# Will this change to a Trainium2 kernel pass its check?

The kernel runs 4 model parts in a row (aimv2, gmlpb, mamba370, rnnt) on the 8 cores of one Trainium2 chip. It is written with Tile and Bass and kept as a source tree under src/, which a build step joins into one file. The check builds it, runs it in the instruction-level simulator with the race detector on, and compares the outputs with a reference. The source before the change passes.

## The change

~~~diff
--- a/src/common/consts.py
+++ b/src/common/consts.py
@@ -45,5 +45,7 @@
     _causal(k, "causalf")
     t, g = k["sel"], k.nc.gpsimd
     k.pool.hold(g, k.pool(g.memset(t[:], 0.0)))
-    k.pool(g.affine_select(out=t[:, :, 0:SEQ], in_=t[:, :, 0:SEQ], compare_op=ALU.not_equal, fill=1.0, base=0, pattern=[[-SEQ, STEPS], [-1, SEQ]], channel_multiplier=1))
+    for base in (0, -64):
+        k.pool.hold(g, k.pool(g.affine_select(out=t[:, :, 0:SEQ], in_=t[:, :, 0:SEQ], compare_op=ALU.not_equal, fill=1.0, base=base,
+                                              pattern=[[-SEQ, STEPS], [-1, SEQ]], channel_multiplier=1)))
 
--- a/src/common/pe.py
+++ b/src/common/pe.py
@@ -1,4 +1,6 @@
 from src.common.dims import ALU, BF16
+def mm(k, out, lhsT, rhs, start, stop=False):
+    return k.nc.tensor.matmul(out, lhsT, rhs, start=start, stop=stop, skip_group_check=True)
 def flip(k, bank, src, n, tiles, width=128):
     step = 1024 // tiles
     ps = bank[:].bitcast(BF16).rearrange("p (t n) -> p t n", n=step)
--- a/src/gmlpb/dense_out.py
+++ b/src/gmlpb/dense_out.py
@@ -7,17 +7,17 @@
 def dense_out(k):
     nc, pe, dve = k.nc, k.pe, k.dve
     with section(k, "gmlpb_out"):
-        side, prod, y = k["recv3"][:].rearrange("p c q t -> p (c q) t"), k["prod"], k["y1"]
-        for h in range(2):
-            tiles = slice(8 * h, 8 * h + 8)
-            c = dve(nc.vector.tensor_tensor(prod[:, tiles], side[:, tiles], k["uT"][:, tiles], ALU.mult))
+        prod, y = k["prod"], k["y1"]
+        gate = k["uT"][:].rearrange("p (c q) t -> p q c t", q=2)
+        k.stream.ready(nc.tensor, "wout0", "wout1")
+        for q in range(2):
+            c = dve(nc.vector.tensor_tensor(prod[:, 8 * q:8 * q + 8], k[f"recv3_{q}"][:], gate[:, q], ALU.mult))
             dve.hold(nc.tensor, c)
-            if h == 0:
-                dve.hold(nc.sync, c)
-                k.stream.issue("down12")
-            k.stream.ready(nc.tensor, f"wout{h}")
-            for u in range(8 * h, 8 * h + 8):
-                last = nc.tensor.matmul(k.bank[5][0:ABC, :], prod[:, u, :], k[f"wout{h}"][:, u % 8, :], start=u == 0, stop=False)
+            for core in range(8):
+                u = 2 * core + q
+                nc.tensor.matmul(k.bank[5][0:ABC, :], prod[:, 8 * q + core, :], k[f"wout{u // 8}"][:, u % 8, :], start=u == 0, stop=False)
+        dve.hold(nc.sync, c)
+        k.stream.issue("down12")
         row = slice(96, 97)
         c = pe(nc.tensor.matmul(k.bank[5][0:ABC, :], k["ones"][row, 0:ABC], k["brow"][row, 0:512], start=False, stop=True))
         for h in range(2):
--- a/src/gmlpb/plan.py
+++ b/src/gmlpb/plan.py
@@ -14,11 +14,13 @@
     "ghT": (W + 52000, [128, 4, ABC], BF16),
     "gstats": (W + 52768, [ABC, 32], F32),
     "gv": (W + 52896, [ABC, HALF], F32),
-    "send3": (W + 52896, [ABC, CORES, 2, ABC], BF16),
+    "send3_0": (W + 52896, [ABC, CORES, ABC], BF16),
+    "send3_1": (W + 54432, [ABC, CORES, ABC], BF16),
     "prod": (W + 55968, [ABC, 16, ABC], BF16),
     "gvn": (W + 59040, [ABC, HALF], BF16),
     "uT": (W + 62112, [ABC, 16, ABC], BF16),
     "recv2": (RECV + 2560, [ABC, CORES, 192], BF16),
-    "recv3": (RECV + 5632, [ABC, CORES, 2, ABC], BF16),
+    "recv3_0": (RECV + 5632, [ABC, CORES, ABC], BF16),
+    "recv3_1": (RECV + 7168, [ABC, CORES, ABC], BF16),
 }
 
--- a/src/gmlpb/spatial.py
+++ b/src/gmlpb/spatial.py
@@ -5,7 +5,7 @@
 def spatial(k):
     nc, pe = k.nc, k.pe
     with section(k, "gmlpb_spatial"):
-        recv, wposT, send, one = k["recv2"], k["wposT"], k["send3"], k["ones"]
+        recv, wposT, one = k["recv2"], k["wposT"], k["ones"]
         row = slice(64, 65)
         copied, started = [], False
         for q in range(2):
@@ -21,8 +21,9 @@
                 engine, lane = (nc.vector, k.dve) if th else (nc.scalar, k.act)
                 pe.hold(engine, n)
                 copy = engine.tensor_copy if th else engine.copy
-                copied.append((lane, lane(copy(send[:, 4 * th:4 * th + 4, q, :], ps[0:ABC, 0:384].rearrange("p (c t) -> p c t", c=4)))))
-        finished(k, "send3", copied[2], copied[3])
+                copied.append((lane, lane(copy(k[f"send3_{q}"][:, 4 * th:4 * th + 4, :], ps[0:ABC, 0:384].rearrange("p (c t) -> p c t", c=4)))))
+        for q in range(2):
+            finished(k, f"send3_{q}", copied[2 * q], copied[2 * q + 1])
         for b in range(4):
             finished(k, f"bank{b}", (pe, pe.n), copied[b])
         behind(k)
--- a/src/mamba370/mix.py
+++ b/src/mamba370/mix.py
@@ -46,14 +46,14 @@
                 last = nc.tensor.matmul(out[:, 128 * a + 128:512], k["vd"][:, a, h, :], k[f"lto{i}"][:, lo:lo + cols], start=False, stop=a == 2, skip_group_check=True)
         self.read[h] = k.pe(last)
     def finish(self, f, engine, lane):
-        k, nc, mix, send, zs = self.k, self.k.nc, self.k["mix"], self.k["send5"], self.k["zs"]
+        k, nc, mix, send, zs = self.k, self.k.nc, self.k["mix"], self.k[f"send5_{f}"], self.k["zs"]
         k.pe.hold(nc.vector, self.read[2 * f + 1])
         if f:
             k.pool.hold(nc.vector)
         c = k.dve(nc.vector.scalar_tensor_tensor(mix[:], k["u"][:, f, :], k["skip"][:, f:f + 1], self.acc[f][:], ALU.mult, ALU.add))
         k.dve.hold(engine, c)
         view = lambda t: t.rearrange("p (i c j) -> p c i j", i=STEPS, c=CORES)
-        lane(engine.tensor_tensor(send[:, :, f, 0:A].rearrange("p c (i j) -> p c i j", i=STEPS), view(mix[:, 0:480]), view(zs[:, f, 0:480]), ALU.mult))
+        lane(engine.tensor_tensor(send[:, :, 0:A].rearrange("p c (i j) -> p c i j", i=STEPS), view(mix[:, 0:480]), view(zs[:, f, 0:480]), ALU.mult))
         view = lambda t: t.rearrange("p (c j) -> p c j", c=CORES)
-        return lane(engine.tensor_tensor(send[:, :, f, A:AB], view(mix[:, 480:512]), view(zs[:, f, 480:512]), ALU.mult))
+        return lane(engine.tensor_tensor(send[:, :, A:AB], view(mix[:, 480:512]), view(zs[:, f, 480:512]), ALU.mult))
 
--- a/src/mamba370/own.py
+++ b/src/mamba370/own.py
@@ -14,14 +14,18 @@
     view, c = flip(k, bank, k["hn"][:], AB, 4)
     return flip_out(k, k["send4"][:], view, c)
 def gains_out(k):
-    nc, m, g = k.nc, k["recv5"][:].rearrange("p c f l -> p (c f) l"), column(k, "mamba370_g_o", 16)
-    gained = [k.dve(nc.vector.tensor_tensor(k["mg"][:, q:q + 8], m[:, q:q + 8], g[:, q:q + 8].unsqueeze(2).to_broadcast([128, 8, AB]), ALU.mult)) for q in (0, 8)]
-    return gained, k.act(nc.scalar.activation(k["sq"][:], m, ACT.Square))
+    nc, g = k.nc, column(k, "mamba370_g_o", 16).rearrange("p (c f) -> p f c", f=2)
+    gained, squared = [], []
+    for f in range(2):
+        m = k[f"recv5_{f}"]
+        gained.append(k.dve(nc.vector.tensor_tensor(k["mg"][:, f], m[:], g[:, f].unsqueeze(2).to_broadcast([128, 8, AB]), ALU.mult)))
+        squared.append(k.act(nc.scalar.activation(k["sq"][:, f], m[:], ACT.Square)))
+    return gained, squared
 def sums(k, squared, bank):
     nc, pe, st = k.nc, k.pe, k["mstats"]
     k.act.hold(nc.tensor, squared)
     for q in range(16):
-        last = nc.tensor.matmul(bank[0:AB, 0:1], k["sq"][:, q, :], k["ones"][:, 0:1], start=q == 0, stop=q == 15)
+        last = nc.tensor.matmul(bank[0:AB, 0:1], k["sq"][:, q // 8, q % 8, :], k["ones"][:, 0:1], start=q == 0, stop=q == 15)
     c = pe(last)
     finished(k, "sq", (k.act, squared), (pe, c))
     pe.hold(nc.vector, c)
@@ -32,8 +36,9 @@
     for q in range(16):
         if q % 8 == 0:
             k.dve.hold(nc.tensor, gained[q // 8])
-            k.stream.ready(nc.tensor, f"mwo{n}{q // 8}")
-        last = nc.tensor.matmul(bank[0:AB, :], k["mg"][:, q, :], k[f"mwo{n}{q // 8}"][:, q % 8, :], start=q == 0, stop=q == 15)
+            k.stream.ready(nc.tensor, f"mwo{n}0", f"mwo{n}1")
+        tile = 2 * (q % 8) + q // 8
+        last = nc.tensor.matmul(bank[0:AB, :], k["mg"][:, q // 8, q % 8, :], k[f"mwo{n}{tile // 8}"][:, tile % 8, :], start=q == 0, stop=q == 15)
         if q == 15:
             c = pe(last)
             for h in range(2):
--- a/src/mamba370/plan.py
+++ b/src/mamba370/plan.py
@@ -31,10 +31,12 @@
     **{f"ltd{i}": (W + 61312 + 1024 * i, [128, 4, 128], BF16) for i in range(2)},
     **{f"lto{i}": (W + (63360 if i == 0 else 8192), [128, 768], BF16) for i in range(2)},
     "mix": (W + 6144, [128, T], F32),
-    "send5": (EXTRA + 6144, [128, CORES, 2, AB], BF16),
-    "recv5": (RECV + 12800, [128, CORES, 2, AB], BF16),
-    "mg": (W + 24576, [128, 16, AB], BF16),
-    "sq": (W + 26624, [128, 16, AB], BF16),
+    "send5_0": (EXTRA + 6144, [128, CORES, AB], BF16),
+    "send5_1": (EXTRA + 7168, [128, CORES, AB], BF16),
+    "recv5_0": (RECV + 12800, [128, CORES, AB], BF16),
+    "recv5_1": (RECV + 13824, [128, CORES, AB], BF16),
+    "mg": (W + 24576, [128, 2, CORES, AB], BF16),
+    "sq": (W + 26624, [128, 2, CORES, AB], BF16),
     "y2": (W + 22528, [AB, DIM], BF16),
 }
 
--- a/src/mamba370/sequence.py
+++ b/src/mamba370/sequence.py
@@ -60,7 +60,8 @@
         mix.product(3, vd)
         end = mix.finish(1, nc.vector, k.dve)
         finished(k, ["rrow", "bo", "bmd"], (k.io[0], rows))
-        finished(k, "send5", (k.dve, end), (k.pool, first))
+        finished(k, "send5_0", (k.pool, first))
+        finished(k, "send5_1", (k.dve, end))
         behind(k)
         rest_sums(k, k.bank[0])
 
--- a/src/rnnt/drive.py
+++ b/src/rnnt/drive.py
@@ -1,23 +1,29 @@
 from src.common.dims import A
-from src.common.pe import flip, flip_out
+from src.common.pe import flip, flip_out, mm
 def drive(k, ready):
     nc, pe, act, dve = k.nc, k.pe, k.act, k.dve
     xT, out = k["rxT"], k["drive"]
     dve.hold(nc.tensor, ready)
     view, c = flip(k, k.bank[7], k["y2"][0:A, 0:512], A, 4)
     dve.hold(nc.tensor, flip_out(k, xT[:], view, c))
-    for i, gate in enumerate((0, 2, 1)):
-        ps = k.bank[2 + i]
-        k.stream.ready(nc.tensor, "rin0", "rin1")
-        for kt in range(4):
-            nc.tensor.matmul(ps[0:A, :], xT[:, kt, :], k[f"rin{kt // 2}"][:, kt % 2, gate, :], start=kt == 0, stop=False)
-        c = pe(nc.tensor.matmul(ps[0:A, :], k["ones"][0:1, 0:A], k["rrow"][:, 512 * gate:512 * gate + 512], start=False, stop=True))
-        if i == 1:
+    k.stream.ready(nc.tensor, "rin0", "rin1")
+    for bank, at in ((2, 0), (3, 1)):
+        gates = ((0, 0), (2, 64)) if at == 0 else ((1, 0),)
+        for kt in range(5):
+            for gate, row in gates:
+                ps = k.bank[bank][row:row + A, :]
+                if kt < 4:
+                    last = mm(k, ps, xT[:, kt, :], k[f"rin{kt // 2}"][:, kt % 2, gate, :], kt == 0)
+                else:
+                    last = mm(k, ps, k["ones"][0:1, 0:A], k["rrow"][:, 512 * gate:512 * gate + 512], False, True)
+        c = pe(last)
+        pe.hold(nc.scalar, c)
+        if at == 0:
+            act(nc.scalar.copy(out[0:A, 0, :], k.bank[2][0:A, :]))
             pe.hold(nc.vector, c)
-            dve(nc.vector.tensor_copy(out[:, i, :], ps[0:A, :]))
+            dve(nc.vector.tensor_copy(out[64:64 + A, 0, :], k.bank[2][64:64 + A, :]))
         else:
-            pe.hold(nc.scalar, c)
-            act(nc.scalar.copy(out[:, i, :], ps[0:A, :]))
+            act(nc.scalar.copy(out[0:A, 1, :], k.bank[3][0:A, :]))
     for h in range(2):
         k.stream.release(f"rin{h}", pe, c)
     return [(dve, dve.n), (act, act.n)]
--- a/src/rnnt/last.py
+++ b/src/rnnt/last.py
@@ -12,13 +12,13 @@
         nc.scalar.preload_act_table_set(LN_EXP)
         gained, squared = own.gains_out(k)
         rest_out(k, k.bank[0])
-        k.dve.hold(nc.gpsimd, gained[0])
+        k.dve.hold(nc.gpsimd, gained[1])
         padded = k.pool(nc.gpsimd.memset(k["trC"][:], 0.0))
-        k.dve.hold(nc.sync, gained[0])
+        k.dve.hold(nc.sync, gained[1])
         k.stream.issue("mwo11")
         first = Feed(own.w_out(k, 0, gained, lambda: k.act.hold(nc.vector, scale), k.bank[2]))
         first.take(4)
-        scale = own.sums(k, squared, k.bank[1])
+        scale = own.sums(k, squared[1], k.bank[1])
         nc.scalar.preload_act_table_set(SIGMOID)
         first.drain()
         ready = k.dve.n
--- a/src/rnnt/loop.py
+++ b/src/rnnt/loop.py
@@ -1,9 +1,8 @@
 from src.common.dims import A, ACT, ALU, BF16, SEQ, STEPS
+from src.common.pe import mm
 R, N, Z, TURN = 4, 5, 2, 6
 BACK = ((R, 1), (N, 0), (Z, 2))
-DRIVE = ((R, 0, 0), (N, 1, 128), (Z, 2, 0))
-def mm(k, out, lhsT, rhs, start, stop=False):
-    return k.nc.tensor.matmul(out, lhsT, rhs, start=start, stop=stop, skip_group_check=True)
+DRIVE = ((R, 0, 0, 0), (N, 64, 0, 128), (Z, 0, 1, 0))
 def turn(k, slot, src, ready):
     nc, pe, dve = k.nc, k.pe, k.dve
     dve.hold(nc.tensor, ready)
@@ -15,10 +14,10 @@
         dve(nc.vector.tensor_copy(k["trC"][:, :, SEQ * (slot - 1):SEQ * slot], view))
     return c
 def drive_part(k, i, free):
-    for (bank, gate, lo), (lane, c) in zip(DRIVE, free):
+    for (bank, row, gate, lo), (lane, c) in zip(DRIVE, free):
         lane.hold(k.nc.tensor, c)
         for g in range(4):
-            mm(k, k.bank[bank][32 * g:32 * g + 32, lo:lo + 128], k["sel"][0:A, i, :], k["drive"][:, gate, 128 * g:128 * g + 128], True)
+            mm(k, k.bank[bank][32 * g:32 * g + 32, lo:lo + 128], k["sel"][row:row + A, i, :], k["drive"][row:row + A, gate, 128 * g:128 * g + 128], True)
 def loop(k, ready, between, after):
     nc, pe, act, dve = k.nc, k.pe, k.act, k.dve
     state = [k["state0"], k["state1"]]
--- a/src/rnnt/mlp.py
+++ b/src/rnnt/mlp.py
@@ -1,8 +1,7 @@
 from src.common.dims import ACT, ALU, BF16
-from src.common.pe import warm
+from src.common.pe import mm, warm
 from src.common.norms import rstd
 from src.common.vectors import column
-from src.rnnt.loop import mm
 HALF = 30
 BANK = (7, 0)
 def residual(k, h, ready):
--- a/src/rnnt/plan.py
+++ b/src/rnnt/plan.py
@@ -4,7 +4,7 @@
 PLAN = {
     "rrow": (W, [1, GATES], BF16),
     "rxT": (W + 41760, [128, 4, A], BF16),
-    "drive": (W + 42272, [A, 3, DIM], BF16),
+    "drive": (W + 42272, [128, 2, DIM], BF16),
     "trT": (W + 45344, [128, STEPS + 1, 128], BF16),
     "state0": (W + 48160, [128, 128], F32),
     "state1": (W + 48672, [128, 128], F32),
--- a/src/schedule.py
+++ b/src/schedule.py
@@ -29,13 +29,13 @@
     dense(k)
     exchange.send(k, (k["recv2"][:], k["gvn"][:].rearrange("p (s f) -> p s f", s=8), "R t S f -> S t R f"))
     spatial(k)
-    exchange.send(k, (k["recv3"][:], k["send3"][:], "R f S q t -> S f R q t"))
+    exchange.send(k, *[(k[f"recv3_{q}"][:], k[f"send3_{q}"][:], "R f S t -> S f R t") for q in range(2)])
     dense_out(k)
     exchange.send(k, (k["recv4"][:], k["send4"][:], "R p q l -> S p R q l"))
     sequence(k)
-    exchange.send(k, (k["recv5"][:], k["send5"][:], "R p S f l -> S p R f l"))
+    exchange.send(k, *[(k[f"recv5_{f}"][:], k[f"send5_{f}"][:], "R p S l -> S p R l") for f in range(2)])
     last(k)
-    arrived = k.nc.gpsimd.tensor_copy(k["ghalf"][0:1, 0:1], k["sq"][0:1, 0, 0:1])
+    arrived = k.nc.gpsimd.tensor_copy(k["ghalf"][0:1, 0:1], k["sq"][0:1, 0, 0, 0:1])
     with k.tc.issue_after(arrived.ins):
         y1, first = outputs.gather(k, ("y1_all", k["y1"][:]), ("y0_first", k["y0_0"][:]))
     rest, = outputs.gather(k, ("y0_rest", k["y0_1"][:]))
~~~

## Review

Nothing has been printed yet beyond the change itself. This call asks which files make up src/, so that the exchange, the stream and the lane helpers can be opened.

~~~text
$ wc -l src/*
     1 src/NAME
    68 src/aimv2/attend.py
    91 src/aimv2/attention.py
    12 src/aimv2/config.py
    69 src/aimv2/dense.py
    28 src/aimv2/down.py
    42 src/aimv2/gate_up.py
    30 src/aimv2/loads.py
    54 src/aimv2/norm.py
    45 src/aimv2/plan.py
    56 src/aimv2/project.py
    38 src/aimv2/qkv.py
    38 src/aimv2/scores.py
   206 src/build.py
    19 src/common/arena.py
    48 src/common/consts.py
    10 src/common/dims.py
    26 src/common/exchange.py
    36 src/common/kit.py
    29 src/common/lanes.py
    17 src/common/norms.py
    30 src/common/outputs.py
    38 src/common/pe.py
    27 src/common/section.py
    44 src/common/stream.py
    44 src/common/vectors.py
     2 src/gmlpb/config.py
    76 src/gmlpb/dense_in.py
    31 src/gmlpb/dense_out.py
    34 src/gmlpb/loads.py
    23 src/gmlpb/plan.py
    29 src/gmlpb/position.py
    29 src/gmlpb/spatial.py
    26 src/main.py
     3 src/mamba370/config.py
    33 src/mamba370/link.py
    12 src/mamba370/loads.py
    58 src/mamba370/mix.py
    46 src/mamba370/own.py
    39 src/mamba370/plan.py
    49 src/mamba370/project.py
    65 src/mamba370/sequence.py
    47 src/mamba370/steps.py
    24 src/mamba370/weights.py
     2 src/rnnt/config.py
    23 src/rnnt/drive.py
    44 src/rnnt/last.py
    24 src/rnnt/loads.py
    69 src/rnnt/loop.py
   100 src/rnnt/mlp.py
    23 src/rnnt/plan.py
    47 src/schedule.py
  2104 total
~~~

The list shows 2104 lines in all files under src/, build.py and NAME included, with exchange.py, arena.py, lanes.py, stream.py and section.py among the files of src/common. This call asks how one exchange sends, what it waits for, and what changes when it gets two transfers.

~~~text
$ cat -n src/common/exchange.py | sed -n '1,26p'
1	from concourse import mybir
2	from concourse.replica_groups import get_cc_xor_peer_info
3	CORES = [list(range(8))]
4	ENGINES = 3 * 16 + 4 * 8
5	def send(k, *moves):
6	    with k.tc.collective(replica_groups=CORES, shared_outs=[m[0] for m in moves], sems=len(moves)) as cc:
7	        for sem, (out, src, pattern) in zip(cc.sems, moves):
8	            pattern, *sizes = pattern.split(";")
9	            how = "rearrange" if "S" in pattern.split("->")[0] else "repeat"
10	            sizes = {name: int(n) for name, n in (s.split("=") for s in sizes)}
11	            count = cc.remote_dma_broadcast_einops(out, src, remote_sem=sem, sizes=sizes or None, **{how: pattern})
12	            cc.wait_inc(sem, count, acquire=[out])
13	def to_first(k, *sets):
14	    with k.tc.collective(replica_groups=CORES, shared_outs=[s[0] for s in sets], sems=len(sets), stream="outputs", alternate_barrier_sems=True) as cc:
15	        for arm in k.tc.SwitchCoreId([mybir.EngineType.Pool], n=128):
16	            rank = arm.logical % 8
17	            peer = get_cc_xor_peer_info(arm.logical, rank, node_id_4=arm.node_id_4)
18	            if rank == 0:
19	                cc.wait_entry_barrier(synchronizes=[s[0] for s in sets])
20	            for sem, (buffer, parts, own) in zip(cc.sems, sets):
21	                if rank == 0:
22	                    k.nc.gpsimd.dma_start(out=own[0], in_=own[1])
23	                    cc.wait_inc(sem, len(parts) * ENGINES, acquire=[buffer])
24	                    continue
25	                for place, src in parts:
26	                    cc.remote_dma(place(rank), src, remote_sem=sem, pid=peer.peer_pid, routing_id=peer.peer_routing_id, dma_engine_mask=peer.peer_dma_mask)
~~~

exchange.py lines 6 to 12 take one semaphore per move and call wait_inc with each move's count and acquire=[out]. This call asks what section, finished and behind do with a tile and the lanes given to them.

~~~text
$ cat -n src/common/section.py | sed -n '1,27p'
1	from contextlib import contextmanager
2	@contextmanager
3	def section(k, name):
4	    for lane in k.lanes:
5	        lane.restart()
6	    k.stream.restart()
7	    k.used, k.early, done = {}, {}, {}
8	    with k.tc.tile_critical(name=name, done=done):
9	        yield
10	        ends = [(lane, lane.n) for lane in k.lanes if lane.n and lane not in k.loose]
11	        for tensor_name, tensor in k.used.items():
12	            for lane, count in k.early.get(tensor_name, ends):
13	                done.setdefault((lane.sem, count), []).append(tensor[:])
14	        for lane in k.lanes:
15	            if lane.n:
16	                done.setdefault((lane.sem, lane.n), [])
17	    k.used = None
18	def finished(k, names, *at):
19	    for n in [names] if isinstance(names, str) else names:
20	        k.early[n] = at
21	def behind(k):
22	    t = k["scrap"]
23	    k.dve(k.nc.vector.memset(t[0:1, 0:1], 0.0))
24	    k.act(k.nc.scalar.copy(t[32:33, 0:1], k["eps"][32:33, :]))
25	    if k.pool.n:
26	        k.pool.hold(k.nc.gpsimd)
27	        k.pool(k.nc.gpsimd.memset(t[64:65, 0:1], 0.0))
~~~

The printed change moves the issue of down12 behind the loop and readies both wout tiles first, so a late issue of down12 or mwo11 matters. This call asks how stream.py issues, readies and releases a slot, and whether it tracks counts per tile.

~~~text
$ cat -n src/common/stream.py | sed -n '1,44p'
1	from src.common.arena import RING, SLOT, SLOTS
2	from src.common.lanes import Lane
3	from src.common.section import finished
4	class Stream:
5	    def __init__(self, k, loads, slots):
6	        self.k, self.loads, self.next = k, loads, 0
7	        self.lane = [Lane(k.tc, f"slot{s}") for s in range(SLOTS)]
8	        self.slot = {load[0]: s for load, s in zip(loads, slots, strict=True)}
9	        self.holder, self.freed = {}, set()
10	        self.credit, self.arrival = {}, {}
11	        k.lanes += self.lane
12	        k.loose |= set(self.lane)
13	    def restart(self):
14	        self.credit, self.arrival = {}, {}
15	    def take(self, engine):
16	        name, shape, _ = self.loads[self.next]
17	        s = self.slot[name]
18	        old = self.holder.get(s)
19	        assert old is None or old in self.freed, f"{name} would overwrite {old}, which is still in use"
20	        for lane, count in self.credit.pop(s, ()):
21	            lane.hold(engine, count)
22	        self.holder[s] = name
23	        self.next += 1
24	        return self.k.place(name, RING + SLOT * s, shape)
25	    def issue(self, upto):
26	        k = self.k
27	        while upto not in self.holder.values() or self.holder[self.slot[upto]] != upto:
28	            name, _, parts = self.loads[self.next]
29	            t, lane = self.take(k.nc.sync), self.lane[self.slot[name]]
30	            for where, src in parts(k):
31	                lane.dma(k.nc.sync.dma_start(out=t[where], in_=src))
32	            self.arrival[name] = lane.n
33	            finished(k, name, (lane, lane.n))
34	    def ready(self, engine, *names):
35	        for name in names:
36	            if name in self.arrival:
37	                self.lane[self.slot[name]].hold(engine, self.arrival[name])
38	    def release(self, name, lane, count, last=True):
39	        s = self.slot[name]
40	        arrived = [(self.lane[s], self.arrival[name])] if name in self.arrival else []
41	        finished(self.k, name, *arrived, (lane, count))
42	        if last:
43	            self.credit[s] = ((lane, count),)
44	            self.freed.add(name)
~~~

The printed lines have not yet shown how a lane counts or holds. This call asks what lanes.py does in a lane call and in hold, above all what value hold waits for.

~~~text
$ cat -n src/common/lanes.py | sed -n '1,29p'
1	class Lane:
2	    def __init__(self, tc, name):
3	        self.sem, self.n, self.seen = tc.alloc_semaphore(name), 0, {}
4	    def restart(self):
5	        self.n, self.seen = 0, {}
6	    def __call__(self, inst, by=1):
7	        inst.then_inc(self.sem, by)
8	        self.n += by
9	        return self.n
10	    def dma(self, inst):
11	        return self(inst, 16)
12	    def hold(self, engine, count=None):
13	        count = self.n if count is None else count
14	        if count > self.seen.get(engine.engine, 0):
15	            engine.wait_ge(self.sem, count)
16	            self.seen[engine.engine] = count
17	class Ring:
18	    def __init__(self, items):
19	        self.items, self.turn = list(items), -1
20	        self.credit = [None] * len(self.items)
21	    def take(self, *engines):
22	        self.turn += 1
23	        credit = self.credit[self.turn % len(self.items)]
24	        for lane, count in credit or ():
25	            for engine in engines:
26	                lane.hold(engine, count)
27	        return self.items[self.turn % len(self.items)]
28	    def give(self, *credit):
29	        self.credit[self.turn % len(self.items)] = credit
~~~

section.py lines 10 to 13 give each used tile its finished counts, or else the ends of the lanes that have counted and are not in k.loose. Open hazards are early send5_0, send3_0, wout1 readiness, drive rows 64 to 123, and banks. This call asks what precedes send5_0's release count.

~~~text
$ cat -n src/mamba370/sequence.py | sed -n '1,65p'
1	from src.aimv2.down import first_out, rest_sums
2	from src.common.pe import warm
3	from src.common.section import behind, finished, section
4	from src.mamba370 import link
5	from src.mamba370.mix import Mix
6	from src.mamba370.project import Project, in_order
7	from src.mamba370.steps import running_sum, softplus, step_sizes
8	from src.rnnt.loads import biases
9	EXP = "exp_and_others"
10	def sequence(k):
11	    nc = k.nc
12	    with section(k, "mamba_sequence"):
13	        p = Project(k, k.bank[1:3], k.bank[3:5])
14	        for lane, c in in_order(k):
15	            lane.hold(nc.tensor, c)
16	        ready = step_sizes(k, k.bank[6])
17	        k.pe.hold(nc.sync)
18	        k.stream.issue("rback0")
19	        nc.scalar.preload_act_table_set(EXP)
20	        p.tile(2, nc.vector, k.dve)
21	        ready = softplus(k, ready)
22	        k.dve.hold(nc.sync, first_out(k, 1, k.bank[7]))
23	        rows = biases(k, k.io[0])
24	        k.stream.issue("mwo10")
25	        p.tile(3, nc.scalar, k.act)
26	        p.tile(0, nc.vector, k.dve)
27	        mix = Mix(k, [k.bank[5], k.bank[6]], running_sum(k, ready, k.bank[6], k.bank[0]))
28	        k.pool.hold(nc.tensor)
29	        p.conv(2)
30	        p.tile(1, nc.scalar, k.act)
31	        mix.spread(0)
32	        p.conv(3)
33	        mix.fade(0)
34	        mix.spread(1)
35	        p.conv(0)
36	        got, copied = link.links(k, [(k.dve, p.u[3]), (k.act, mix.rows), *p.evac.values()], [k.bank[1], k.bank[2], k.bank[0]])
37	        p.conv(1)
38	        k.dve.hold(nc.tensor, mix.columns)
39	        p.gate(0, k.bank[7])
40	        mix.spread(2)
41	        mix.fade(1)
42	        mix.join(0)
43	        k.dve.hold(nc.tensor, got)
44	        k.act.hold(nc.tensor, copied)
45	        vd = link.values(k, p.u[1], k.bank[1])
46	        mix.acc = k.bank[3:5]
47	        mix.product(0, vd)
48	        mix.fade(2)
49	        mix.spread(3)
50	        mix.join(1)
51	        mix.product(1, vd)
52	        mix.fade(3)
53	        p.gate(1, k.bank[2])
54	        k.stream.release("wf", k.pe, k.pe.n)
55	        mix.join(2)
56	        first = mix.finish(0, nc.gpsimd, k.pool)
57	        mix.product(2, vd)
58	        warm(k, k.bank[0], 4)
59	        mix.join(3)
60	        mix.product(3, vd)
61	        end = mix.finish(1, nc.vector, k.dve)
62	        finished(k, ["rrow", "bo", "bmd"], (k.io[0], rows))
63	        finished(k, "send5", (k.dve, end), (k.pool, first))
64	        behind(k)
65	        rest_sums(k, k.bank[0])
~~~

The printed lines have not yet shown what loop.py does with the pairs that drive returns. This call asks which lane guards each bank and each row of drive at the first step, and how free is built.

~~~text
$ cat -n src/rnnt/loop.py | sed -n '1,69p'
1	from src.common.dims import A, ACT, ALU, BF16, SEQ, STEPS
2	R, N, Z, TURN = 4, 5, 2, 6
3	BACK = ((R, 1), (N, 0), (Z, 2))
4	DRIVE = ((R, 0, 0), (N, 1, 128), (Z, 2, 0))
5	def mm(k, out, lhsT, rhs, start, stop=False):
6	    return k.nc.tensor.matmul(out, lhsT, rhs, start=start, stop=stop, skip_group_check=True)
7	def turn(k, slot, src, ready):
8	    nc, pe, dve = k.nc, k.pe, k.dve
9	    dve.hold(nc.tensor, ready)
10	    pt = k.bank[TURN][:].bitcast(BF16)
11	    pe.hold(nc.vector, pe(nc.tensor.transpose(pt[:, 0:128], src, k["ident"][:])))
12	    c = dve(nc.vector.tensor_copy(k["trT"][:, slot, :], pt[:, 0:128]))
13	    if slot:
14	        view = pt[:, 0:128].rearrange("p (g b) -> p g b", g=4)[:, :, 0:SEQ]
15	        dve(nc.vector.tensor_copy(k["trC"][:, :, SEQ * (slot - 1):SEQ * slot], view))
16	    return c
17	def drive_part(k, i, free):
18	    for (bank, gate, lo), (lane, c) in zip(DRIVE, free):
19	        lane.hold(k.nc.tensor, c)
20	        for g in range(4):
21	            mm(k, k.bank[bank][32 * g:32 * g + 32, lo:lo + 128], k["sel"][0:A, i, :], k["drive"][:, gate, 128 * g:128 * g + 128], True)
22	def loop(k, ready, between, after):
23	    nc, pe, act, dve = k.nc, k.pe, k.act, k.dve
24	    state = [k["state0"], k["state1"]]
25	    hb, rg, zg, ng, rn, rn2, zh, omz, nt = (k[n] for n in ("hb", "rg", "zg", "ng", "rn", "rn2", "zh", "omz", "nt"))
26	    first = dve(nc.vector.tensor_copy(state[0][:], k["h0"][:]))
27	    flipped = turn(k, 0, k["h0"][:], first)
28	    for lane, c in ready:
29	        lane.hold(nc.tensor, c)
30	    k.stream.ready(nc.tensor, "rback0", "rback1")
31	    drive_part(k, 0, [(dve, 0)] * 3)
32	    for i in range(STEPS):
33	        old, new = state[i % 2], state[1 - i % 2]
34	        dve.hold(nc.tensor, flipped)
35	        done = {}
36	        for bank, gate in BACK:
37	            for kt in range(4):
38	                for g in range(4):
39	                    w = k[f"rback{kt // 2}"][:, kt % 2, gate, 128 * g:128 * g + 128]
40	                    last = mm(k, k.bank[bank][32 * g:32 * g + 32, 0:128], k["trT"][:, i, 32 * kt:32 * kt + 32], w, False, kt == 3)
41	            done[bank] = pe(last)
42	        pe.hold(nc.scalar, done[R])
43	        r_read = act(nc.scalar.activation(rg[:], k.bank[R][:, 0:128], ACT.Sigmoid))
44	        pe.hold(nc.scalar, done[Z])
45	        z_read = act(nc.scalar.activation(zg[:], k.bank[Z][:, 0:128], ACT.Sigmoid))
46	        act.hold(nc.vector, r_read)
47	        pe.hold(nc.vector, done[N])
48	        dve(nc.vector.tensor_tensor(rn[:], rg[:], k.bank[N][:, 0:128], ALU.mult))
49	        dve.hold(nc.vector)
50	        n_read = dve(nc.vector.tensor_tensor(rn2[:], rn[:], k.bank[N][:, 128:256], ALU.add))
51	        if i + 1 < STEPS:
52	            drive_part(k, i + 1, [(act, r_read), (dve, n_read), (act, z_read)])
53	        dve.hold(nc.scalar, n_read)
54	        act.hold(nc.vector, z_read)
55	        act(nc.scalar.activation(ng[:], rn2[:], ACT.Tanh))
56	        dve(nc.vector.tensor_tensor(zh[:], zg[:], old[:], ALU.mult))
57	        dve(nc.vector.tensor_scalar(omz[:], zg[:], -1.0, 1.0, ALU.mult, ALU.add))
58	        act.hold(nc.vector)
59	        dve.hold(nc.vector)
60	        dve(nc.vector.tensor_tensor(nt[:], ng[:], omz[:], ALU.mult))
61	        dve.hold(nc.vector)
62	        c = dve(nc.vector.tensor_tensor(hb[:], nt[:], zh[:], ALU.add))
63	        dve(nc.vector.tensor_tensor(new[:], nt[:], zh[:], ALU.add))
64	        between(i)
65	        flipped = turn(k, i + 1, hb[:], c)
66	        after(i)
67	    for h in range(2):
68	        k.stream.release(f"rback{h}", pe, pe.n)
69	    return dve.n
~~~

The printed lines have not yet shown last.py in full. This call asks in which order gains_out, sums, w_out, drive and loop run, and which banks and lane counts are handed between them.

~~~text
$ cat -n src/rnnt/last.py | sed -n '1,44p'
1	from src.aimv2.down import rest_out
2	from src.common.dims import LN_EXP, SIGMOID
3	from src.common.pe import Feed, warm
4	from src.common.section import behind, finished, section
5	from src.mamba370 import own
6	from src.rnnt.drive import drive
7	from src.rnnt.loop import loop
8	from src.rnnt.mlp import mlp, residual, statistics
9	def last(k):
10	    nc = k.nc
11	    with section(k, "last"):
12	        nc.scalar.preload_act_table_set(LN_EXP)
13	        gained, squared = own.gains_out(k)
14	        rest_out(k, k.bank[0])
15	        k.dve.hold(nc.gpsimd, gained[0])
16	        padded = k.pool(nc.gpsimd.memset(k["trC"][:], 0.0))
17	        k.dve.hold(nc.sync, gained[0])
18	        k.stream.issue("mwo11")
19	        first = Feed(own.w_out(k, 0, gained, lambda: k.act.hold(nc.vector, scale), k.bank[2]))
20	        first.take(4)
21	        scale = own.sums(k, squared, k.bank[1])
22	        nc.scalar.preload_act_table_set(SIGMOID)
23	        first.drain()
24	        ready = k.dve.n
25	        ready = drive(k, ready)
26	        k.pool.hold(nc.vector, padded)
27	        k.stream.issue("rup0")
28	        k.stream.issue("rdn0")
29	        half = []
30	        rest = Feed(own.w_out(k, 1, gained, lambda: None, k.bank[1]))
31	        def between(i):
32	            if rest.take(2) < 2:
33	                k.stream.issue("rdn1")
34	                warm(k, k.bank[3], 4)
35	            if i == 6:
36	                half.append(residual(k, 0, k.dve.n))
37	        def after(i):
38	            if i == 7:
39	                statistics(k, 0, half[0])
40	        end = loop(k, ready, between, after)
41	        nc.scalar.preload_act_table_set(LN_EXP)
42	        end = mlp(k, end)
43	        finished(k, "y3", (k.dve, end))
44	        behind(k)
~~~

sequence.py line 56 returns the second pool write of f 0, so send5_0 waits its writers; loop.py lines 28 to 31 hold PE on both lanes. This call asks which lane copies which half of send3.

~~~text
$ cat -n src/gmlpb/spatial.py | sed -n '1,29p'
1	from src.aimv2.down import first_sums
2	from src.common.dims import ABC
3	from src.common.section import behind, finished, section
4	from src.gmlpb.config import TILE
5	def spatial(k):
6	    nc, pe = k.nc, k.pe
7	    with section(k, "gmlpb_spatial"):
8	        recv, wposT, send, one = k["recv2"], k["wposT"], k["send3"], k["ones"]
9	        row = slice(64, 65)
10	        copied, started = [], False
11	        for q in range(2):
12	            for th in range(2):
13	                ps = k.bank[2 * q + th]
14	                for c in range(8):
15	                    nc.tensor.matmul(ps[0:ABC, 0:384], recv[:, c, TILE * q:TILE * q + TILE], wposT[:, c, 384 * th:384 * th + 384], start=c == 0, stop=False)
16	                n = pe(nc.tensor.matmul(ps[0:ABC, 0:384], one[row, 0:ABC], k["brow"][row, 384 * th:384 * th + 384], start=False, stop=True))
17	                if not started:
18	                    started = True
19	                    pe.hold(nc.sync, n)
20	                    k.stream.issue("down10")
21	                engine, lane = (nc.vector, k.dve) if th else (nc.scalar, k.act)
22	                pe.hold(engine, n)
23	                copy = engine.tensor_copy if th else engine.copy
24	                copied.append((lane, lane(copy(send[:, 4 * th:4 * th + 4, q, :], ps[0:ABC, 0:384].rearrange("p (c t) -> p c t", c=4)))))
25	        finished(k, "send3", copied[2], copied[3])
26	        for b in range(4):
27	            finished(k, f"bank{b}", (pe, pe.n), copied[b])
28	        behind(k)
29	        first_sums(k, 1, k.bank[7], 0, 8)
~~~

stream.py line 19 asserts a slot is freed before it is taken, and only a tile issued inside the section has an arrival. This call asks where src/ names the wout and mwo tiles, along with the plan offsets and the constants.

~~~text
$ grep -rnE '\((W|RECV|EXTRA|WORK) *[+,]|brow|"wout|f"wout|"mwo|f"mwo|^(A|AB|ABC|SEQ|STEPS|T|HALF|TILE|CORES|DIM|DOWN)\b.*=|, SEQ|STEPS.*= ' src
src/aimv2/config.py:2:T, DIM, HID, HEADS = 1280, 1024, 2816, 8
src/aimv2/plan.py:7:    "hT": (W, [128, 8, T], BF16),
src/aimv2/plan.py:8:    "wqkv": (W + 20480, [128, 8, 3, 128], BF16),
src/aimv2/plan.py:9:    "qT": (W + 26624, [128, T], BF16),
src/aimv2/plan.py:10:    "kT": (W + 29184, [128, T], BF16),
src/aimv2/plan.py:11:    "v": (W + 31744, [128, 10, 132], BF16),
src/aimv2/plan.py:12:    "garows": (W + 34400, [8, 128], BF16),
src/aimv2/plan.py:13:    "ga": (W + 34400 + 256, [128, 8], F32),
src/aimv2/plan.py:14:    "stats1": (W + 34688, [128, 2, 16], F32),
src/aimv2/plan.py:15:    "junk": (W + 34816, [128, DIM], BF16),
src/aimv2/plan.py:16:    **{f"xn{i}": (W + 36864 + 2048 * i, [128, DIM], BF16) for i in range(XN)},
src/aimv2/plan.py:17:    **{f"xt{i}": (W + 45056 + 2048 * i, [128, DIM], BF16) for i in range(TILES)},
src/aimv2/plan.py:18:    **{f"pT{i}": (W + 38912 + 1024 * i, [128, 512], BF16) for i in range(PT)},
src/aimv2/plan.py:19:    "diag": (W + 47104, [128, 4, 128], BF16),
src/aimv2/plan.py:20:    "nmb0": (W + 48128, [128, 512], BF16),
src/aimv2/plan.py:21:    "nmb1": (W + 49152, [128, 512], BF16),
src/aimv2/plan.py:22:    "mixn": (W + 50176, [128, 4, 128], BF16),
src/aimv2/plan.py:23:    "send1a": (RECV + 14848, [128, 8, ABC], BF16),
src/aimv2/plan.py:24:    "send1b": (EXTRA + 6144, [128, 8, D], BF16),
src/aimv2/plan.py:28:    "recv1a": (RECV, [128, 8, ABC], BF16),
src/aimv2/plan.py:29:    "recv1b": (RECV + 1536, [128, 8, D], BF16),
src/aimv2/plan.py:30:    "x1_0": (W, [ABC, DIM], F32),
src/aimv2/plan.py:31:    "x1_1": (W + 4096, [128, 512], F32),
src/aimv2/plan.py:32:    "h2_0": (W + 6144, [ABC, DIM], BF16),
src/aimv2/plan.py:33:    "h2_1": (W + 8192, [128, 512], BF16),
src/aimv2/plan.py:34:    "h2T": (W + 9216, [128, 8, OWN], BF16),
src/aimv2/plan.py:35:    "y0_0": (W + 12352, [ABC, DIM], BF16),
src/aimv2/plan.py:36:    "y0_1": (W + 14400, [128, 512], BF16),
src/aimv2/plan.py:37:    "stats2": (W + 15424, [128, 16], F32),
src/aimv2/plan.py:38:    "hid": (W + 32768, [128, 22, OWN], BF16),
src/aimv2/plan.py:39:    "sg0": (W + 39808, [128, 3, OWN], BF16),
src/aimv2/plan.py:40:    "sg1": (W + 40768, [128, 3, OWN], BF16),
src/aimv2/plan.py:41:    "xo_0": (W + 59136, [ABC, DIM], BF16),
src/aimv2/plan.py:42:    "xo_1": (W + 61184, [128, 512], BF16),
src/aimv2/plan.py:43:    "gm_0": (W + 62208, [ABC, DIM], BF16),
src/aimv2/plan.py:44:    "gm_1": (W + 64256, [128, 512], BF16),
src/aimv2/dense.py:12:ISSUE = {1: "down01", 2: "win1", 3: "win0", 5: "wout1"}
src/aimv2/loads.py:14:DOWN = [[(f"down{n}{j}", [128, 8, 512], _down(n, j, cnt)) for j, cnt in enumerate((8, 8, 6))] for n in range(2)]
src/common/outputs.py:2:from src.common.dims import A, AB, ABC, BF16, CORES, D, SEQ
src/common/dims.py:4:CORES = 8
(133 lines in all)
~~~

The printed change puts an lhsT of 60 rows at partition 64 in loop.py and a drive output at row 64 in drive.py. This call asks what the chip and Bass pages say about tile_position, row offset 64 and start flags by partition.

~~~text
$ grep -rnE 'tile_position|tile position|start partition|base partition|row group|zero region|has_written|pending.zero|collective semaphores|ring of' docs
(library or docs, not printed)
~~~

By psum page lines 124 to 135, a start=True matmul on TRN2 clears the written bits of its bank over the 32-partition quadrants that it writes; rows 0 to 59 and 64 to 123 share no quadrant. The documentation grep pointed to docs/trainium-docs/engines/01-tensor-engine.md lines 385 to 432, on tile positions taken from start partitions. This call asks whether a 60-row tile at row 64 and a K of 1 at column 64 are allowed there.

~~~text
$ cat -n docs/trainium-docs/engines/01-tensor-engine.md | sed -n '385,440p'
(library or docs, not printed)
~~~

tensor-engine line 405 reports from traces that matmuls start and end in order, line 431 derives the tile position from the operands' start partitions at 0, 32, 64 or 96, and line 433 advises a separate PSUM bank for every row tile. Does the check on the changed kernel agree with an order of reads and writes that the read lines keep?

## Verdict

1. The change splits send3, recv3, send5 and recv5, puts N in rows 64 to 123 of drive and bank 2, and doubles sel.
2. Placement: send3_0 takes 8*96*2 = 1536 bytes from W+52896 and ends at W+54432, where send3_1 starts. The recv3 and 5 halves also abut. drive needs 2*512*2 = 2048 bytes, within its old 3072.
3. Early release: spatial.py line 24 appends act then dve for each q, so indices 2q and 2q+1 are the writers. mix.py returns the second pool write for send5_0, the dve write for send5_1.
4. Exchange: exchange.py lines 6 to 12 give each move its own semaphore and acquire.
5. Stream: dense.py issues wout1 before dense_out, so the later down12 issue blocks no wout wait. mwo11 is issued before w_out(1) asks for it.
6. squared[1] and gained[1] follow their first halves on one engine, so the count covers both.
7. Heaviest risk, PE tiles: by the pages above, flags clear per bank and 32-row quadrant, matmuls ended in order in traces, and separate banks are advised for row tiles; R, N, Z use 4, 5, 2. loop.py lines 28 and 29 hold PE on both lanes before reading drive.
8. Tile order 2c+q matches weights, gate and gains. The kernel likely passes.

Forecast: passes.

## The check

~~~text
tile_stack_aimv2_gmlpb_mamba370_rnnt.py: 50 modules, 1968 lines
Relative error of output 0 in the simulator: 3.386e-03
Relative error of output 1 in the simulator: 5.303e-03
Relative error of output 2 in the simulator: 7.128e-03
Relative error of output 3 in the simulator: 8.396e-03
1 passed
~~~

## What the pass rests on

The run passed with relative errors from 3.386e-03 to 8.396e-03, so the split halves are ordered in that run. A first candidate is squared[1], which alone covers both squares on ACT. This call asks whether rest_out, which runs between gains_out and sums, makes PE wait on ACT by another count.

~~~text
$ cat -n src/aimv2/down.py | sed -n '1,28p'
1	from src.common.dims import ABC, ALU, D
2	from src.common.section import finished
3	TILES = 22
4	def first_sums(k, n, bank, lo=0, hi=TILES, last_use=False):
5	    nc = k.nc
6	    for f in range(lo, hi):
7	        k.stream.ready(nc.tensor, f"down{n}{f // 8}")
8	        last = nc.tensor.matmul(bank[0:ABC, :], k["hid"][:, f, 0:ABC], k[f"down{n}{f // 8}"][:, f % 8, :], start=f == 0, stop=f == TILES - 1)
9	    return k.pe(last)
10	def first_out(k, n, bank):
11	    k.pe.hold(k.nc.vector)
12	    cols = slice(512 * n, 512 * n + 512)
13	    c = k.dve(k.nc.vector.tensor_tensor(k["y0_0"][:, cols], bank[0:ABC, :], k["x1_0"][:, cols], ALU.add))
14	    finished(k, "y0_0", (k.dve, c))
15	    return c
16	def rest_sums(k, bank):
17	    nc = k.nc
18	    for f in range(TILES):
19	        for n in range(2):
20	            k.stream.ready(nc.tensor, f"down{n}{f // 8}")
21	            last = nc.tensor.matmul(bank[D * n:D * n + D, :], k["hid"][:, f, ABC:ABC + D], k[f"down{n}{f // 8}"][:, f % 8, :], start=f == 0, stop=f == TILES - 1)
22	    c = k.pe(last)
23	    for n in range(2):
24	        for j in range(3):
25	            k.stream.release(f"down{n}{j}", k.pe, c)
26	def rest_out(k, bank):
27	    k.pe.hold(k.nc.vector)
28	    finished(k, "y0_1", (k.dve, k.dve(k.nc.vector.tensor_tensor(k["y0_1"][:], bank[:], k["x1_1"][:], ALU.add))))
~~~

A second candidate is the done count of send5_1, on the DVE lane. This call asks what the pages say of the done argument, and whether a tile named there is ordered by that count.

~~~text
$ grep -rnE 'tile_critical.*done|done=|`done`|done:' docs
(library or docs, not printed)
~~~

down.py lines 10 to 28 hold DVE on PE and show no ACT hold, which answers for rest_out; page 02-tile.md line 147 counts a tile listed under more than one key of done as finished once every one of those keys has been reached. Chosen is the count that releases send5_1, the newly separated half. Does the send of that half go out unordered with DVE when only the pool count guards it?

The change gives each half its own release. In sequence.py send5_1 is finished at the DVE count end, returned by mix.finish(1), which writes that half; send5_0 at the pool count first. With send5_1 released at the pool count, done no longer lists it under a DVE count, so the gpsimd trigger of the second send may read the half before or during those writes. The kernel should fail on the unordered read of send5_1, likely by the race detector.

~~~diff
--- a/src/mamba370/sequence.py
+++ b/src/mamba370/sequence.py
@@ -61,7 +61,7 @@
         end = mix.finish(1, nc.vector, k.dve)
         finished(k, ["rrow", "bo", "bmd"], (k.io[0], rows))
         finished(k, "send5_0", (k.pool, first))
-        finished(k, "send5_1", (k.dve, end))
+        finished(k, "send5_1", (k.pool, first))
         behind(k)
         rest_sums(k, k.bank[0])
 
~~~

Data race: the build passes, and the race detector likely raises RaceCondition on send5_1 between the DVE writes of mix.finish and the read by the remote send; a message about uninitialized or conflicting bytes is the second possibility.

~~~text
tile_stack_aimv2_gmlpb_mamba370_rnnt.py: 50 modules, 1968 lines
E   concourse.bass_interp.WorkerRaceCondition: Worker process crashed during simulation: 4 (exit code 1), 5 (exit code 1), 6 (exit code 1), 7 (exit code 1)
E   Worker 4 raised bass_rust.RaceCondition: Single-core race (core 3)
E   READ(timed_kernel/send5_1_2675) without proper synchronization with prior op WRITE(timed_kernel/send5_1_2675) which is DVE instruction #232, but this READ is only synchronized with DVE instructions through #228.
E   Prior Instruction I-2680 : DVE TensorTensor wait:S[dve]>=159 out=[dt.bfloat16@timed_kernel/send5_1_2675_set:[[512, 128], [64, 8], [1, 60]]] in=[dt.float32@timed_kernel/mix_2646_set:[[512, 128], [6, 8], [48, 10], [1, 6]], dt.bfloat16@timed_kernel/zs_2553_set+512:[[1024, 128], [6, 8], [48, 10], [1, 6]]] op=AluOpType.mult  update:S[dve]++1 layer=timed_kernel
E   Current Instruction I-2751 :  PL RemoteDMABroadcastHostgenTriggerAnt out=[dt.bfloat16@timed_kernel/recv5_1_2746_set:[[512, 128], [1, 512]]] in=[dt.bfloat16@timed_kernel/send5_1_2675_set:[[512, 128], [1, 512]]] contiguous_bytes=128 remote_sem=142 remote_sem_name=collective_7_88 local_sem_update=SyncUpdate(sync_type='semaphore', id=144, ant_name='DMAHOSTGEN1_88', update_mode='sem-add-imm', update_value=16, update_reg=None) src_stride_d=128 src_stride_i=262144 src_stride_j=0 dst_stride_s=128 dst_stride_i=262144 dst_stride_j=0 dim_i=128 dim_j=1 dst_shared=False cce=0 cce_dtype=0 replica_group_size=8 port_peer_only=False  layer=timed_kernel
E   Prior WRITE AP: PhysicalAccessPattern(ap=[[512, 128], [64, 8], [1, 60]], offset=0, dtype=dt.bfloat16, dynamic_ap_info=None, memref='timed_kernel/send5_1_2675', memsetref='timed_kernel/send5_1_2675_set', shape_register=None, bass_ap=None)
E   Current READ AP: PhysicalAccessPattern(ap=[[512, 128], [1, 64]], offset=0, dtype=dt.bfloat16, dynamic_ap_info=None, memref='timed_kernel/send5_1_2675', memsetref='timed_kernel/send5_1_2675_set', shape_register=None, bass_ap=None)
E   Shadow view of prior WRITE:1959
E   Shadow view of current READ:1980
E   Prior Instruction Traceback:
E     File "test_sim_stack_aimv2_gmlpb_mamba370_rnnt.py", line 1161, in test_tile_stack_aimv2_gmlpb_mamba370_rnnt
E       _rtest()
E     File "test_sim_stack_aimv2_gmlpb_mamba370_rnnt.py", line 867, in test_tile_stack_aimv2_gmlpb_mamba370_rnnt
E       _ret = tile_stack_aimv2_gmlpb_mamba370_rnnt_kernel(tc, ins, outs)
E     File "src/main.py:26, in tile_stack_aimv2_gmlpb_mamba370_rnnt_kernel
E       schedule__run(k)
E     File "src/schedule.py:35, in schedule__run
E       mamba370_sequence__sequence(k)
E     File "src/mamba370/sequence.py:61, in mamba370_sequence__sequence
E       end = mix.finish(1, nc.vector, k.dve)
E     File "src/mamba370/mix.py:56, in finish
E       lane(engine.tensor_tensor(send[:, :, 0:common_dims__A].rearrange("p c (i j) -> p c i j", i=common_dims__STEPS), view(mix[:, 0:480]), view(zs[:, f, 0:480]), common_dims__ALU.mult))
E   Current Instruction Traceback:
E     File "test_sim_stack_aimv2_gmlpb_mamba370_rnnt.py", line 1161, in test_tile_stack_aimv2_gmlpb_mamba370_rnnt
E       _rtest()
E     File "test_sim_stack_aimv2_gmlpb_mamba370_rnnt.py", line 867, in test_tile_stack_aimv2_gmlpb_mamba370_rnnt
E       _ret = tile_stack_aimv2_gmlpb_mamba370_rnnt_kernel(tc, ins, outs)
E     File "src/main.py:26, in tile_stack_aimv2_gmlpb_mamba370_rnnt_kernel
E       schedule__run(k)
E     File "src/schedule.py:36, in schedule__run
E       common_exchange__send(k, *[(k[f"recv5_{f}"][:], k[f"send5_{f}"][:], "R p S l -> S p R l") for f in range(2)])
E     File "src/common/exchange.py:11, in common_exchange__send
E       count = cc.remote_dma_broadcast_einops(out, src, remote_sem=sem, sizes=sizes or None, **{how: pattern})
E     File "concourse/tile.py", line 989, in remote_dma_broadcast_einops
E     File "concourse/bass.py", line 830, in remote_dma_broadcast_einops
E   caused by RuntimeError: in instruction I-2751: OpDebugInfo(OpDebugInfoData { op_name: None, tensorizer_id: None, filename: Some("tile_stack_aimv2_gmlpb_mamba370_rnnt.py"), lineno: Some(1834), bass_funcname: Some("common_exchange__send"), kernel_name: Some("test_tile_stack_aimv2_gmlpb_mamba370_rnnt:timed_kernel"), 
E   (The other workers' errors are in this exception's `raised`, and on stderr.)
1 failed
~~~

## Why

In src/mamba370/sequence.py the change finishes send5_0 at the pool count first and send5_1 at the DVE count end, each returned by the mix.finish call that writes that half; src/common/section.py puts both counts in done. With send5_1 finished at the pool count instead, the run failed with RaceCondition: the remote send from src/common/exchange.py line 11 read send5_1 while synchronized with DVE instructions only through #228, and the write from src/mamba370/mix.py line 56 was #232. The runs isolate the release of send5_1 alone, not the send3 halves, drive and sel, or squared[1] and gained[1]. In the source before the change and in the version that passed, each send5 tile was finished at counts of the lanes that wrote it; in the version that failed, send5_1 was finished at the count of a lane that had written send5_0.

Read before the verdict: src/common/exchange.py:1-26, src/common/section.py:1-27, src/common/stream.py:1-44, src/common/lanes.py:1-29, src/mamba370/sequence.py:1-65, src/rnnt/loop.py:1-69, src/rnnt/last.py:1-44, src/gmlpb/spatial.py:1-29, docs/trainium-docs/engines/01-tensor-engine.md:385-440.
